# Will this change to a Trainium2 kernel pass its check?

The kernel runs 4 model parts in a row (falcon, t5enc, olmo, t5dec) on the 8 cores of one Trainium2 chip. It is written with Tile and Bass and kept as a source tree under src/, which a build step joins into one file. The check builds it, runs it in the instruction-level simulator with the race detector on, and compares the outputs with a reference. The source before the change passes.

## The change

~~~diff
--- a/src/t5dec/layer.py
+++ b/src/t5dec/layer.py
@@ -37,14 +37,14 @@
         [self.x] = x.tiles
         own_columns(self, "vector", self.xs[:], self.x)
         self_attention(self, WARM_K, WARM_S, WARM_V)
-        self.stream(gate_up(self, 0) + gate_up(self, 1), behind=self.ex.last_send, desc=BUSY, name="t5dec_up")
+        share_tiles(self, (0, 1))
         memory_units(self, UNITS_B)
-        share_tiles(self)
+        share_tiles(self, (2, 3))
         self._project_self()
     def cross_attention(self):
         self.ex.settle("shared")
-        loads = gate_up(self, 2) + gate_up(self, 3) + down(self, DOWN_AHEAD)
-        self.stream(loads, behind=self.ex.arrived["q1"], desc=FREE, name="t5dec_up2")
+        loads = [load for n in range(4) for load in gate_up(self, n)] + down(self, DOWN_AHEAD)
+        self.stream(loads, behind=self.ex.arrived["q1"], desc=FREE, name="t5dec_up")
         cross_attention(self)
         self.keep_warm(WARM_MIX2, 3)
         x2n, copied = self._project_cross()
--- a/src/t5dec/memory.py
+++ b/src/t5dec/memory.py
@@ -10,11 +10,11 @@
         ps, cut = st.bank(6 + part, [P, 8, P], BF, f"mps{n}{part}"), range(8 * part, 8 * part + 8)
         out, blocks = memT[:, cut.start : cut.stop, :], [slots[:, i, :] for i in cut]
         st.transpose(ps, out, blocks, (("dve", 0), ("act", 5)))
-def share_tiles(st):
-    for n in range(OWN_TILES):
+def share_tiles(st, own):
+    for n in own:
         src, dst = st.memT[n][:], st.memT[OWN_TILES + n][:]
         st.ex.send(f"mem{n}", lambda rank: [(ALL_ENGINES, src, [(rank ^ 1, dst)])], settle="shared", apart=True)
-    for n in range(OWN_TILES):
+    for n in own:
         st.ex.arrive(f"mem{n}", [st.memT[OWN_TILES + n]])
 def k_unit(st, j):
     ps = st.bank("units", [P, 2, P], name=f"kps{j}")
--- a/src/t5dec/self_attention.py
+++ b/src/t5dec/self_attention.py
@@ -105,5 +105,5 @@
     pT, rq = self_v(st, 2, lambda: self_probT(st, prob, sums))
     st.keep_warm(warm_v, bank=0)
     mix = self_mix(st, pT, rq)
-    gather_slots(st.ex, "mix1", st.mix1_all, mix)
+    gather_slots(st.ex, "mix1", st.mix1_all, mix, settle="shared")
 
~~~

## Review

The diff moves half of share_tiles ahead of memory_units and changes the stream of gate_up loads. What does src/t5dec/layer.py order around share_tiles, the stream of gate_up and the settle call?

~~~text
$ cat -n src/t5dec/layer.py | sed -n '1,74p'
1	from src.common.exchange import gather_slots
2	from src.common.handover import own_columns
3	from src.common.hw import KD, P
4	from src.common.program import Layer
5	from src.common.stream import BUSY, FREE
6	from src.t5dec.config import (
7	    DOWN_AHEAD, DOWN_BEHIND, T, UNITS_A, UNITS_B, UNITS_C, WARM_K, WARM_MIX2, WARM_S, WARM_U2, WARM_V, half,
8	)
9	from src.t5dec.cross_attention import cross_attention
10	from src.t5dec.ffn import hidden_tiles, output, slots_part
11	from src.t5dec.memory import memory_units, share_tiles
12	from src.t5dec.plan import (
13	    PLAN, SLOTS, attention_tiles, down, first_loads, gate_up, landing_tiles, more_loads, projection_loads,
14	)
15	from src.t5dec.project import gained, project_residual, residual_by_token, send_square_sums
16	from src.t5dec.self_attention import gains, self_attention
17	class Decoder(Layer):
18	    covers = True
19	    def __init__(self, program, ins, out):
20	        super().__init__(program, ins, out, PLAN)
21	    def load_first(self):
22	        self.stream(first_loads(self), desc=BUSY, name="t5dec_first")
23	    def load_more(self, behind):
24	        self.stream(projection_loads(self), behind=behind, desc=BUSY, name="t5dec_qkv")
25	    def load_rest(self, behind):
26	        self.stream(more_loads(self), behind=behind, desc=BUSY, name="t5dec_more")
27	    def begin(self, part):
28	        if part == 0:
29	            attention_tiles(self)
30	        memory_units(self, UNITS_A[part])
31	        if part == 1:
32	            gains(self, "g_a", [P, KD], "o (p k) -> o k p", 5)
33	    def exchange(self):
34	        landing_tiles(self)
35	        return self.block(SLOTS)
36	    def self_attention(self, x):
37	        [self.x] = x.tiles
38	        own_columns(self, "vector", self.xs[:], self.x)
39	        self_attention(self, WARM_K, WARM_S, WARM_V)
40	        self.stream(gate_up(self, 0) + gate_up(self, 1), behind=self.ex.last_send, desc=BUSY, name="t5dec_up")
41	        memory_units(self, UNITS_B)
42	        share_tiles(self)
43	        self._project_self()
44	    def cross_attention(self):
45	        self.ex.settle("shared")
46	        loads = gate_up(self, 2) + gate_up(self, 3) + down(self, DOWN_AHEAD)
47	        self.stream(loads, behind=self.ex.arrived["q1"], desc=FREE, name="t5dec_up2")
48	        cross_attention(self)
49	        self.keep_warm(WARM_MIX2, 3)
50	        x2n, copied = self._project_cross()
51	        self.stream(down(self, DOWN_BEHIND), behind=copied, desc=FREE, name="t5dec_down")
52	        self.keep_warm(WARM_U2, 3)
53	        return x2n
54	    def feed_forward(self, x2n):
55	        hidden_tiles(self)
56	        output(self, x2n)
57	    def _project_self(self):
58	        def send(m, u):
59	            if m == 1:
60	                gather_slots(self.ex, "u1", self.u1_all, u)
61	        x0g = gained(self, "x0g", self.xsT, self.g_c)
62	        parts = [(slice(0, T), lambda k: self.mix1_all[:, k, :])]
63	        self.x1, sq = project_residual(self, "o", "wo", parts, self.xsT, x0g, self.g_c, (2, 3), send)
64	        memory_units(self, UNITS_C[0])
65	        send_square_sums(self, "o", sq, 4, "q1", self.rows1)
66	        gained(self, "x1g", self.x1, self.g_m)
67	        memory_units(self, UNITS_C[1])
68	    def _project_cross(self):
69	        def send(m, u):
70	            gather_slots(self.ex, f"u2{m}", slots_part(self.u2_all, m), u[:, m, :])
71	        parts = [(half(a), lambda k, a=a: self.mix2_all[:, a, k, :]) for a in range(2)]
72	        x2, sq = project_residual(self, "co", "wco", parts, self.x1, self.x1g, self.g_m, (2, 4), send)
73	        send_square_sums(self, "co", sq, 5, "q2", self.rows2)
74	        return residual_by_token(self, x2, (0, 1))
~~~

layer.py line 1 imports from src/common/exchange.py, likely the home of send, arrive and settle. How does send count semaphores, and what does the settle name do when several sends share it?

~~~text
$ cat -n src/common/exchange.py | sed -n '1,80p'
1	from contextlib import contextmanager
2	from concourse import bass
3	from src.common.arena import flat
4	from src.common.hw import ENG, N_CORES, WHOLE_CHIP
5	from src.common.routes import arms, engines_to, mask_of
6	COLUMNS = dict(repeat="R p f -> S p R f")
7	ROWS = dict(repeat="R p f -> S (R p) f")
8	SPREAD = dict(repeat="R (i j) f -> S (R i) (j f)", sizes={"i": 16, "j": 8})
9	TO_OWNERS = dict(rearrange="R (S t) c -> S (t R) c")
10	class Group:
11	    def __init__(self, slot):
12	        self.slot, self.due, self.sources = slot, [0] * N_CORES, [[] for _ in range(N_CORES)]
13	class Exchange:
14	    def __init__(self, tc, cc, number):
15	        self.tc, self.nc, self.cc, self.number = tc, tc.nc, cc, number
16	        self._free, self._slots, self._groups, self._due = iter(cc.sems), {}, {}, {}
17	        self.arrived = {}
18	    def slot(self, name):
19	        if name not in self._slots:
20	            self._slots[name] = next(self._free)
21	        return self._slots[name]
22	    def share(self, name, other):
23	        self._slots[name] = self._slots[other]
24	    def _owe(self, name, counts):
25	        due = self._due.setdefault(name, [0] * N_CORES)
26	        for rank, count in counts:
27	            due[rank] += count
28	    def _group(self, name):
29	        if name not in self._groups:
30	            self._groups[name] = Group(self.slot(("settle", name)))
31	        return self._groups[name]
32	    def _key(self, name):
33	        return f"sent{self.number}" + ("" if name is None else f".{name}")
34	    def covered(self, inst, name=None):
35	        reason = "the arrivals cover this core's own block"
36	        self.tc.declare_no_dep(inst.ins, group=self._key(name), reason=reason)
37	        return inst
38	    def broadcast(self, name, dst, src, *, settle=None, **pattern):
39	        group = self._group(settle) if settle else None
40	        count = self.cc.remote_dma_broadcast_einops(
41	            dst, src, remote_sem=self.slot(name), local_sem=group and group.slot, **pattern
42	        )
43	        self._owe(name, [(rank, count) for rank in range(N_CORES)])
44	        for rank in range(N_CORES) if group else ():
45	            group.due[rank] += self.nc.gpsimd.remote_dma_broadcast_local_sem_inc
46	            group.sources[rank].append(src)
47	        for key in (self._key(None), self._key(name)):
48	            self.tc.add_to_no_dep_group(key, self.cc.last_trigger.ins)
49	    def gather(self, name, dst, src, *, settle=None, **pattern):
50	        self.broadcast(name, dst, src, settle=settle, **pattern)
51	        self.arrive(name, [dst])
52	    def _post(self, arm, name, moves, group):
53	        to = [[(*arm.to(rank, engines), dst) for rank, dst in dsts] for engines, _, dsts in moves]
54	        local = group and group.slot
55	        if len(moves) == 1 and len(to[0]) == 1:
56	            (engines, src, _), [[(pnc, rid, dst)]] = moves[0], to
57	            return self.cc.remote_dma(
58	                dst, src, remote_sem=self.slot(name), local_sem=local, pid=pnc, routing_id=rid,
59	                dma_engine_mask=mask_of(engines),
60	            )
61	        return self.cc.remote_dma_fused(
62	            [
63	                bass.RemoteDMATransfer(
64	                    dma_engine_mask=mask_of(engines), srcs=[src],
65	                    dsts=[bass.Dst(dst, rid=rid, pnc=pnc, write_sem=self.slot(name).sem) for pnc, rid, dst in dsts],
66	                )
67	                for (engines, src, _), dsts in zip(moves, to)
68	            ],
69	            local_sem=local,
70	        )
71	    def send(self, name, plan, *, settle=None, apart=False):
72	        group = self._group(settle) if settle else None
73	        plans = [plan(rank) for rank in range(N_CORES)]
74	        for rank, moves in enumerate(plans):
75	            used = [e for lane, _, _ in moves for e in lane]
76	            assert len(used) == len({*used}), (rank, used)
77	            for lane, src, dsts in moves:
78	                self._owe(name, [(to, len(lane)) for to, _ in dsts])
79	                if group:
80	                    group.due[rank] += len(lane)
~~~

What do the remaining lines of src/common/exchange.py, past line 80, say of gathers and settling?

~~~text
$ cat -n src/common/exchange.py | sed -n '81,158p'
81	                    group.sources[rank].append(src)
82	        for arm in arms(self.tc):
83	            if plans[arm.rank]:
84	                sent = self._post(arm, name, plans[arm.rank], group)
85	                if apart:
86	                    self.tc.declare_no_dep(sent.ins, group=self._key(None), reason="it shares no bytes with them")
87	    def deliver(self, name, plan, tiles, **how):
88	        self.send(name, plan, **how)
89	        self.arrive(name, tiles)
90	    @property
91	    def last_send(self):
92	        return self.cc.last_trigger
93	    def arrive(self, name, tiles, *, rank=None, hold=False):
94	        due = self._due[name]
95	        if rank is None:
96	            assert len({*due}) == 1 and due[0], (name, due)
97	        count = due[rank or 0]
98	        marker = self.cc.wait_inc(self.slot(name), count, acquire=[t[:] for t in tiles], block_collective=hold)
99	        if rank is None:
100	            del self._due[name]
101	        self.arrived[name] = marker
102	        return marker
103	    def settle(self, name):
104	        group = self._groups[name]
105	        due, sources = group.due, group.sources
106	        group.due, group.sources = [0] * N_CORES, [[] for _ in range(N_CORES)]
107	        if len({*due}) == 1:
108	            every = []
109	            for ap in (ap for one in sources for ap in one):
110	                if not any(ap is one for one in every):
111	                    every.append(ap)
112	            if due[0]:
113	                self.cc.wait_inc(group.slot, due[0], acquire_for_writing=every, block_collective=True)
114	            return
115	        for arm in arms(self.tc):
116	            if due[arm.rank]:
117	                self.cc.wait_inc(
118	                    group.slot, due[arm.rank], acquire_for_writing=sources[arm.rank], block_collective=True
119	                )
120	    def to_rank0(
121	        self, name, tile, pieces, cuts=((0, N_CORES),), *, store=None, own=False, lanes=None, settle=None,
122	        engines=(ENG.Pool,), last=True,
123	    ):
124	        slot_of = {rank: (name, n) for n, (lo, hi) in enumerate(cuts) for rank in range(lo, hi)}
125	        lanes = lanes or [engines_to(rank, 0) for rank in range(N_CORES)]
126	        group = self._group(settle) if settle else None
127	        senders = range(0 if own else 1, N_CORES)
128	        for rank in senders:
129	            self._owe(slot_of[rank], [(0, len(pieces) * len(lanes[rank]))])
130	            for _, src in pieces if group else ():
131	                group.due[rank] += len(lanes[rank])
132	                group.sources[rank].append(src)
133	        for arm in arms(self.tc, engines):
134	            for cols, src in pieces if arm.rank in senders else ():
135	                move = (lanes[arm.rank], src, [(0, tile[:, arm.rank, cols])])
136	                self._post(arm, slot_of[arm.rank], [move], group)
137	            for n, (lo, hi) in enumerate(cuts) if arm.rank == 0 and last else ():
138	                if any(self._due.get((name, n), ())):
139	                    self.arrive((name, n), [tile[:, lo:hi, :]], rank=0)
140	                if store:
141	                    store(lo, hi)
142	        for n in range(len(cuts)) if last else ():
143	            self._due.pop((name, n), None)
144	    def close(self):
145	        for name in self._groups:
146	            self.settle(name)
147	        assert not self._due, f"never awaited: {self._due}"
148	        assert next(self._free, None) is None, "more slots than names"
149	@contextmanager
150	def opened(program, slots, landings):
151	    tc = program.tc
152	    program.blocks += 1
153	    with tc.collective(replica_groups=WHOLE_CHIP, sems=slots, shared_outs=[t[:] for t in landings]) as cc:
154	        ex = Exchange(tc, cc, program.blocks)
155	        yield ex
156	        ex.close()
157	def gather_slots(ex, name, dst, src, settle=None):
158	    ex.gather(name, flat(dst), flat(src), settle=settle, **SPREAD)
~~~

exchange.py shows that settle waits for group.due on one slot and passes each source as acquire_for_writing, with block_collective=True; close asserts the slot count at line 148. What do memory_units and share_tiles in src/t5dec/memory.py touch?

~~~text
$ cat -n src/t5dec/memory.py | sed -n '1,48p'
1	from src.common.hw import BF, KD, P, tokens
2	from src.common.order import run
3	from src.common.products import evacuate, onto_columns, onto_tokens
4	from src.common.routes import ALL_ENGINES
5	from src.t5dec.config import OWN_TILES
6	from src.t5dec.self_attention import gains, own_x_columns
7	def transpose_mem(st, n):
8	    memT, slots = st.memT[n], st.t[f"mem{n}"][:].rearrange("r (d k) -> r k d", k=KD)
9	    for part in range(2):
10	        ps, cut = st.bank(6 + part, [P, 8, P], BF, f"mps{n}{part}"), range(8 * part, 8 * part + 8)
11	        out, blocks = memT[:, cut.start : cut.stop, :], [slots[:, i, :] for i in cut]
12	        st.transpose(ps, out, blocks, (("dve", 0), ("act", 5)))
13	def share_tiles(st):
14	    for n in range(OWN_TILES):
15	        src, dst = st.memT[n][:], st.memT[OWN_TILES + n][:]
16	        st.ex.send(f"mem{n}", lambda rank: [(ALL_ENGINES, src, [(rank ^ 1, dst)])], settle="shared", apart=True)
17	    for n in range(OWN_TILES):
18	        st.ex.arrive(f"mem{n}", [st.memT[OWN_TILES + n]])
19	def k_unit(st, j):
20	    ps = st.bank("units", [P, 2, P], name=f"kps{j}")
21	    for part in range(2):
22	        for ct in range(2):
23	            pairs = onto_columns(st.wck, st.memT[j], ct, range(8 * part, 8 * part + 8))
24	            st.products(ps[:, ct, :], pairs, first=(part, ct) == (0, 0), last=(part, ct) == (1, 1))
25	    evacuate(st, "act", st.kT[:, :, tokens(j)], ps[:])
26	def v_unit(st, j, parts=(0, 1), bank="units", engine="act"):
27	    if 0 in parts:
28	        st.vps = st.bank(bank, [P, st.v.shape[2]], name=f"vps{j}")
29	    ks = range(0 if 0 in parts else KD // 2, KD if 1 in parts else KD // 2)
30	    pairs = onto_tokens(st.memT[j], st.wcv, ks)
31	    st.products(st.vps[:], pairs, first=0 in parts, last=1 in parts)
32	    if 1 in parts:
33	        evacuate(st, engine, st.v[:, j, :], st.vps[:])
34	def small_gains(st):
35	    gains(st, "g_c", [P, 2], "o (q k) -> o k q", 5)
36	    gains(st, "g_m", [P, 2], "o (q k) -> o k q", 4)
37	def memory_units(st, order):
38	    part = lambda n: lambda j: v_unit(st, j, (n,), 0, "dve")
39	    run(order, {
40	        "T": lambda j: transpose_mem(st, j),
41	        "K": lambda j: k_unit(st, j),
42	        "V": lambda j: v_unit(st, j),
43	        "v": part(0),
44	        "w": part(1),
45	        "*": lambda n: st.keep_warm(n, bank=0),
46	        "X": lambda _: own_x_columns(st),
47	        "G": lambda _: small_gains(st),
48	    })
~~~

The diff adds settle="shared" to the mix1 gather in src/t5dec/self_attention.py, while exchange.py groups local increments by that name. What is the mix source tile, and what precedes the gather at its last line?

~~~text
$ cat -n src/t5dec/self_attention.py | sed -n '40,108p'
40	    ps = st.bank(bank, [P, CW], name="vsps")
41	    st.products(ps[:], onto_tokens(st.hT, st.wv, range(0, KD // 2)), last=False)
42	    result = between()
43	    st.products(ps[:], onto_tokens(st.hT, st.wv, range(KD // 2, KD)), first=False)
44	    evacuate(st, "act", st.tile("vs", [P, CW])[:], ps[:], gain=st.rs1[:])
45	    return result
46	def weight_by_head(st, sums, bank):
47	    nc = st.nc
48	    rinv, rb = st.tile("ss_rinv", [P, HL], F32), st.tile("ss_rb", [P, HL, 32], F32)
49	    nc.vector.reciprocal(rinv[:], sums[:])
50	    nc.vector.tensor_copy(out=rb[:], in_=rinv[:].unsqueeze(2).broadcast_to([P, HL, 32]))
51	    ps = st.bank(bank, [P, T], name="ss_rps")
52	    nc.tensor.transpose(ps[:], rb[:].rearrange("t h i -> t (h i)"), st.consts.identf[:])
53	    rq = st.tile("ss_rq", [P, T], F32)
54	    evacuate(st, "act", rq[:], ps[:])
55	    return rq
56	def self_scores(st):
57	    scores = [st.bank(2 + par, [P, 2, P], name=f"ss{par}") for par in range(2)]
58	    for par in range(2):
59	        open_with_mask(st, scores[par][:], heads=2)
60	    for pair in range(2):
61	        for par in range(2):
62	            rows = half_rows(par)
63	            qk = [(st.qsT[rows, pair, :], st.ksT[rows, pair, :])]
64	            st.products(scores[par][:, pair, :], qk, first=False, last=pair == 1)
65	    return scores
66	def self_softmax(st, scores):
67	    nm, bias, sums = (st.tile(name, [P, HL], F32) for name in ("ss_nm", "ss_bias", "ss_sum"))
68	    prob, scale = st.tile("ss_p", [P, HL, P]), st.scale1[:]
69	    for par in range(2):
70	        of_par = lambda t: t[:].rearrange("p (pair par) -> p par pair", par=2)[:, par, :]
71	        negated_row_max(st, of_par(nm), scores[par][:])
72	        evacuate(st, "dve", of_par(bias), of_par(nm), gain=scale)
73	        for pair in range(2):
74	            h = 2 * pair + par
75	            one = slice(h, h + 1)
76	            exponents(st, prob[:, h, :], scores[par][:, pair, :], scale=scale, bias=bias[:, one], sums=sums[:, one])
77	    return prob, sums
78	def self_probT(st, prob, sums):
79	    rq = weight_by_head(st, sums, 4)
80	    pps = st.bank(5, [P, HL, T], BF, "ss_pps")
81	    for h in (0, 2, 1, 3):
82	        st.nc.tensor.transpose(pps[:, h, :], prob[:, h, :], st.consts.ident[:])
83	    pT = st.tile("ss_pT", [P, HL, T])
84	    evacuate(st, "dve", pT[:], pps[:])
85	    return pT, rq
86	def self_mix(st, pT, rq):
87	    mps = st.bank(4, [P, 2, T], name="ss_mps")
88	    cols = st.vs[:].rearrange("r (h i m) -> r h m i", h=HL, m=2)
89	    for m in range(2):
90	        for h in range(HL):
91	            out = mps[32 * h : 32 * h + 32, m, :]
92	            st.products(out, [(cols[:, h, m, :], pT[:, h, :])], first=m == 0, last=m == 1)
93	    mix = st.tile("ss_mix", [P, 2, T])
94	    times_rows(st, mix[:], mps[:], rq[:])
95	    return mix
96	def self_attention(st, warm_k, warm_s, warm_v):
97	    ssq = x_squares(st)
98	    x_transposed(st)
99	    self_qk(st, "qsT", "wq", 2)
100	    x_scales(st, ssq, 5)
101	    self_qk(st, "ksT", "wk", 3, scaled=True)
102	    st.keep_warm(warm_k, bank=0)
103	    prob, sums = self_softmax(st, self_scores(st))
104	    st.keep_warm(warm_s, bank=0)
105	    pT, rq = self_v(st, 2, lambda: self_probT(st, prob, sums))
106	    st.keep_warm(warm_v, bank=0)
107	    mix = self_mix(st, pT, rq)
108	    gather_slots(st.ex, "mix1", st.mix1_all, mix)
~~~

layer.py imports gate_up, down, SLOTS and landing_tiles from src/t5dec/plan.py. Where does the plan place memT, mix1_all and the gate_up tiles, and how many slots does it reserve?

~~~text
$ cat -n src/t5dec/plan.py | sed -n '1,48p'
1	from src.common.arena import Plan
2	from src.common.hw import CW, D, F32, KD, N_CORES, P
3	from src.common.stream import Load, as_row, weight
4	from src.t5dec.config import FL, HALF, KF, OWN_TILES, RT, S, T
5	PLACES = {
6	    "wq": 104, "wk": 112, "wv": 120, "wck": 128,
7	    "wg0": 104, "wu0": 109, "wg1": 114, "wu1": 119, **{f"cs_p{n}": 124 + 2 * n for n in range(4)},
8	    "cs_pT0": 132, "cs_pT1": 134,
9	    "wcv": 20, "wo": 87, "wcq": 58, "wco": 66, "wd4": 87, "wd5": 89.5, "cs_pT2": 60, "cs_pT3": 62,
10	    **{f"memT{n}": 172 + 4 * n for n in range(RT)}, "wd6": 172, "wd7": 174.5,
11	    **{f"{name}{n}": 177.5 + 0.5 * (3 * n + i) for n in range(5) for i, name in enumerate(("gs", "gl", "us"))},
12	    **{f"mem{n}": 136 + 4 * n for n in range(OWN_TILES)}, "wg2": 136, "wu2": 141, "wg3": 146, "wu3": 151,
13	    **{f"wd{n}": 156 + 2.5 * n for n in range(4)},
14	    "g_a_row": 84, "g_c_row": 84, "g_m_row": 84.5,
15	    "mix1_all": 0, "u1_all": 4, "mix2_all": 8, "u2_all": 12, "outg": 16, "hid_all": 74,
16	    "kT": 28, "hT": 40, "v": 44,
17	}
18	SHELVES = ((48, 58), (166, 172), (96, 104))
19	PLAN = Plan(PLACES, SHELVES, dict(units=(1, 0)))
20	SLOTS = 3 + 4 + 1 + 5 + 4 + 1 + 2
21	def landing_tiles(st):
22	    slots = [KD, T]
23	    st.make(dict(mix1_all=slots, u1_all=slots, u2_all=slots, mix2_all=[2, KD, HALF], hid_all=[KF, T]))
24	    st.tiles(("rows1", "rows2"), [N_CORES, T], F32)
25	    st.arriving = st.lands(st.mix1_all, st.u1_all, st.u2_all, st.mix2_all, st.hid_all, st.rows1, st.rows2)
26	    st.lands(*st.memT[OWN_TILES:], st.tile("outg", [P, N_CORES, CW]))
27	def attention_tiles(st):
28	    st.memT = st.numbered("memT", RT, [P, KD, P])
29	    st.make(dict(xs=[CW], kT=[2, S], v=[RT, CW]))
30	def row(st, name, n):
31	    return [as_row(st.tile(f"{name}_row", [1, n]), st.ins[name][:])]
32	def square(st, name):
33	    return [weight(st, name, [P, KD, CW], name[0] + "_" + name[1:])]
34	def memory(st, n):
35	    return [Load(st.tile(f"mem{n}", [P, D]), st.ins["mem"][P * n : P * n + P, :])]
36	def gate_up(st, n):
37	    cut = slice(4 * n, 4 * n + 4)
38	    parts = (("wg", "w_gate"), ("wu", "w_up"))
39	    return [weight(st, f"{t}{n}", [P, 4, FL], src, cut=cut) for t, src in parts]
40	def down(st, parts):
41	    return [weight(st, f"wd{n}", [P, 5, CW], "w_down", cut=slice(5 * n, 5 * n + 5)) for n in parts]
42	def first_loads(st):
43	    return row(st, "g_a", D) + memory(st, 0) + square(st, "wck") + memory(st, 1)
44	def projection_loads(st):
45	    return square(st, "wq") + square(st, "wk") + square(st, "wv")
46	def more_loads(st):
47	    loads = memory(st, 2) + row(st, "g_c", CW) + row(st, "g_m", CW) + square(st, "wcv")
48	    return loads + memory(st, 3) + square(st, "wo") + square(st, "wcq") + square(st, "wco")
~~~

layer.py calls self.stream with behind and desc. What does src/common/stream.py do with those two arguments, and on which queue does it issue the loads?

~~~text
$ cat -n src/common/stream.py | sed -n '1,54p'
1	from src.common.hw import P
2	from src.common.order import hold_back
3	SEMS = 16
4	BUSY, FREE = 2048, 8192
5	class Load:
6	    def __init__(self, tile, src, out=None, queue="sync"):
7	        self.tile, self.src, self.out, self.queue = tile, src, tile[:] if out is None else out, queue
8	def by_partition(src):
9	    return src.rearrange("(p k) n -> p k n", p=P)
10	def by_tile(src):
11	    return src.rearrange("(k p) n -> p k n", p=P)
12	def weight(layer, name, shape, src, rows=by_partition, cut=None):
13	    whole = rows(layer.ins[src][:, :])
14	    return Load(layer.tile(name, shape), whole if cut is None else whole[:, cut, :])
15	def in_cuts(tile, src, cuts):
16	    return [Load(tile, src[:, lo:hi], tile[:, lo:hi]) for lo, hi in cuts]
17	def as_row(tile, src):
18	    return Load(tile, src.rearrange("(o c) -> o c", o=1))
19	def on_all(tile, src):
20	    return Load(tile, src.unsqueeze(0).broadcast_to((P, src.shape[0])))
21	class Section:
22	    def __init__(self, ins):
23	        self.ins = ins
24	class Stream:
25	    def __init__(self, tc):
26	        self.tc, self.nc, self.turn = tc, tc.nc, 0
27	        self.sems, self.seen = [tc.alloc_semaphore(f"stream{n}") for n in range(SEMS)], {}
28	    def _turns(self, loads, together):
29	        turns, count = [], {}
30	        for n in range(len(loads)):
31	            sem = self.sems[(self.turn + (0 if together else n)) % SEMS]
32	            count[sem.name] = count.get(sem.name, 0) + 16
33	            turns.append((sem, count[sem.name]))
34	        self.turn += 1 if together else len(loads)
35	        return [turns[-1]] * len(loads) if together else turns
36	    def __call__(self, loads, *, behind=None, in_flight=SEMS, desc=None, together=False, name="loads"):
37	        turns, done = self._turns(loads, together), {}
38	        for load, turn in zip(loads, turns):
39	            tile = load.tile.tensor.name
40	            assert self.seen.setdefault(tile, loads) is loads, f"{tile} is in two lists: its parts would load in turn"
41	            done.setdefault(turn, []).append(load.tile)
42	        with self.tc.tile_critical(done=done, name=name):
43	            section = self.tc.active_crit_inst
44	            for n, (load, (sem, _)) in enumerate(zip(loads, turns)):
45	                queue = getattr(self.nc, load.queue)
46	                if n >= in_flight and not together:
47	                    queue.wait_ge(*turns[n - in_flight])
48	                how = {} if desc is None else {"max_dma_last_dim": desc}
49	                queue.dma_start(out=load.out, in_=load.src, **how).then_inc(sem, 16)
50	        if behind is not None:
51	            hold_back(self.tc, section, behind, "leave the DMA engines to the exchange")
52	        return Section(section)
53	    def plain(self, queue, dst, src):
54	        return getattr(self.nc, queue).dma_start(dst, src)
~~~

stream.py spreads loads over 16 semaphores and hands the section to hold_back; plan.py places wg0 to wu1 at 104 to 124. Candidate hazards: memT0 or memT1 sent before written, stream semaphores, the shared count. What do UNITS_A, UNITS_B, UNITS_C and DOWN_AHEAD contain?

~~~text
$ cat -n src/t5dec/config.py | sed -n '1,38p'
1	from src.common.hw import ALL8, CW, N_CORES, P
2	T = 128
3	S = 1024
4	HD = 64
5	HL = CW // HD
6	FF = 5120
7	FL = FF // N_CORES
8	KF = FF // P
9	RT = S // P
10	OWN_TILES = RT // 2
11	HALF = T // 2
12	EPS = 1e-06
13	def input_shard_spec():
14	    cols = (None, ALL8)
15	    return {
16	        "w_q": cols,
17	        "w_k": cols,
18	        "w_v": cols,
19	        "w_o": cols,
20	        "w_cq": cols,
21	        "w_ck": cols,
22	        "w_cv": cols,
23	        "w_co": cols,
24	        "w_gate": cols,
25	        "w_up": cols,
26	        "w_down": cols,
27	        "mem": ("hbm", None),
28	        "g_c": (ALL8,),
29	        "g_m": (ALL8,),
30	    }
31	UNITS_A = ("T0", "T1 K0 K1")
32	UNITS_B = "X0 T2 K2 V0 G0 V1 T3 V2"
33	UNITS_C = ("K3", "K4 K5 V3 K6 V4 V5 K7")
34	UNITS_X = ("v6 w6", "v7 w7", "", "")
35	WARM_K, WARM_S, WARM_V, WARM_MIX2, WARM_U2 = 1, 5, 2, 13, 7
36	DOWN_AHEAD, DOWN_BEHIND = (0, 1, 2), (3, 4, 5, 6, 7)
37	def half(a):
38	    return slice(HALF * a, HALF * a + HALF)
~~~

config.py shows UNITS_A transposes memT0 and memT1, UNITS_B memT2 and memT3; DOWN_AHEAD is 0, 1, 2. plan.py gives addresses and takes Plan from src/common/arena.py. How does the arena decide that two tiles may overlap?

~~~text
$ cat -n src/common/arena.py | sed -n '1,80p'
1	from src.common.hw import BF, F32, P, size_of, width
2	KB = 1024
3	SBUF_BYTES = 212_832
4	CONST_BYTES = 2_112
5	TOP = SBUF_BYTES - CONST_BYTES
6	BANKS, BANK_BYTES = 8, 2048
7	LINE = 32
8	def at_kb(kb):
9	    at = int(kb * KB)
10	    assert at == kb * KB and at % LINE == 0, kb
11	    return at
12	def lines(size):
13	    return -(-size // LINE) * LINE
14	class Arena:
15	    def __init__(self, sbuf, psum):
16	        self.sbuf, self.psum, self.rooms = sbuf, psum, []
17	    def tile(self, name, shape, dtype, at, limit=TOP):
18	        size = width(shape, dtype)
19	        assert 0 <= at and at + size <= limit, f"{name}: {at} + {size} is beyond {limit}"
20	        return self.sbuf.tile(list(shape), dtype, name=name, offset=at)
21	    def bank(self, index, shape=(P, 512), dtype=F32, name="bank"):
22	        assert 0 <= index and index * BANK_BYTES + width(shape, dtype) <= BANKS * BANK_BYTES, (name, index)
23	        return self.psum.tile(list(shape), dtype, name=name, offset=index * BANK_BYTES)
24	    def close(self):
25	        for room in self.rooms:
26	            stale = room.places.keys() - room.taken
27	            assert not stale, f"places that nobody took: {sorted(stale)}"
28	class Ring:
29	    def __init__(self, members):
30	        self.members, self.turn = list(members), -1
31	    def next(self):
32	        self.turn = (self.turn + 1) % len(self.members)
33	        return self.members[self.turn]
34	class Plan:
35	    def __init__(self, places, shelves=(), rings=None):
36	        self.places, self.shelves, self.rings = places, shelves, rings or {}
37	        for lo, hi in shelves:
38	            assert at_kb(lo) < at_kb(hi) <= TOP, (lo, hi)
39	class Room:
40	    def __init__(self, arena, plan):
41	        self.arena, self.plan, self.places = arena, plan, plan.places
42	        self.shelves = [[at_kb(lo), at_kb(hi)] for lo, hi in plan.shelves]
43	        self.rings = {name: Ring(banks) for name, banks in plan.rings.items()}
44	        self.shelved, self.turns, self.taken = {}, {}, set()
45	        arena.rooms.append(self)
46	    def _shelve(self, name, size):
47	        for shelf in self.shelves:
48	            if shelf[0] + size <= shelf[1]:
49	                shelf[0] += size
50	                return shelf[0] - size
51	        raise AssertionError(f"no shelf has {size} bytes for {name}: {self.shelves}")
52	    def tile(self, name, shape, dtype=BF, *, place=None, plus=0, bufs=1):
53	        size, key = lines(width(shape, dtype)), place or name
54	        self.taken.add(key)
55	        if key in self.places:
56	            at = at_kb(self.places[key]) + plus
57	            for lo, hi in self.plan.shelves:
58	                assert at + bufs * size <= at_kb(lo) or at >= at_kb(hi), f"{name} reaches into the shelf {lo}..{hi}"
59	        else:
60	            if key not in self.shelved:
61	                self.shelved[key] = self._shelve(key, bufs * size)
62	            at = self.shelved[key]
63	        if bufs > 1:
64	            at += self.turns.setdefault(key, Ring(range(bufs))).next() * size
65	        return self.arena.tile(name, shape, dtype, at)
66	    def bank(self, key, shape=(P, 512), dtype=F32, name=None):
67	        index = self.rings[key].next() if key in self.rings else key
68	        return self.arena.bank(index, shape, dtype, name or f"bank{index}")
69	def view(tile, offset, shape, dtype=BF):
70	    unit, size = size_of(tile.dtype), width([P, *shape], dtype)
71	    assert offset % unit == 0 and size % unit == 0, (offset, size)
72	    part = tile[:, offset // unit : (offset + size) // unit]
73	    if dtype != tile.dtype:
74	        part = part.bitcast(dtype)
75	    if len(shape) == 1:
76	        return part
77	    names = "abcd"[: len(shape)]
78	    return part.rearrange(f"p ({' '.join(names)}) -> p {' '.join(names)}", **dict(zip(names[1:], shape[1:])))
79	def flat(ap, keep=1):
80	    names = "abcdef"[: len(ap.shape)]
~~~

exchange.py calls wait_inc on cc, and remote_dma, remote_dma_fused and the broadcast there with local_sem. Where in lib/concourse are these defined, so that the meaning of local_sem, acquire_for_writing and block_collective can be read?

~~~text
$ grep -rnE 'def (remote_dma|wait_inc|remote_dma_broadcast_einops|remote_dma_fused|_trigger|last_trigger|declare_no_dep|collective|tile_critical)|remote_dma_broadcast_local_sem_inc|acquire_for_writing' lib/concourse
(library or docs, not printed)
~~~

Grep pointed to lib/concourse/tile.py lines 629 to 801 for wait_inc and the collective text. What do those lines rule about a send's local semaphore?

~~~text
$ cat -n lib/concourse/tile.py | sed -n '615,694p'
(library or docs, not printed)
~~~

tile.py showed that with local_sem Tile does not follow the send's completion, so the settle wait has to guard ss_mix. The writers of ss_mix before settle are still open: arena.py shows shelved tiles get distinct bytes per key within one Room, but Room.tile accepts place=, which lets two names share one key and its bytes. Which tiles in src use place=, and where do ss_mix and mix1_all occur?

~~~text
$ grep -rnE 'place=|ss_mix|mix1_all|SwitchCoreId|rebase|tc\.If|tc\.Switch' src
src/common/arena.py:52:    def tile(self, name, shape, dtype=BF, *, place=None, plus=0, bufs=1):
src/common/routes.py:43:    for arm in tc.SwitchCoreId(list(engines), n=ARMS):
src/common/planner.py:121:        return self.tile(name, shape, dtype, place=place, plus=plus, bufs=bufs)
src/t5dec/self_attention.py:93:    mix = st.tile("ss_mix", [P, 2, T])
src/t5dec/self_attention.py:108:    gather_slots(st.ex, "mix1", st.mix1_all, mix)
src/t5dec/layer.py:62:        parts = [(slice(0, T), lambda k: self.mix1_all[:, k, :])]
src/t5dec/plan.py:15:    "mix1_all": 0, "u1_all": 4, "mix2_all": 8, "u2_all": 12, "outg": 16, "hid_all": 74,
src/t5dec/plan.py:23:    st.make(dict(mix1_all=slots, u1_all=slots, u2_all=slots, mix2_all=[2, KD, HALF], hid_all=[KF, T]))
src/t5dec/plan.py:25:    st.arriving = st.lands(st.mix1_all, st.u1_all, st.u2_all, st.mix2_all, st.hid_all, st.rows1, st.rows2)
src/t5dec/cross_attention.py:54:def cross_mix(st, a, par, bank=None):
src/t5dec/cross_attention.py:90:    cross_mix(st, 0, 0, 7)
src/t5dec/cross_attention.py:92:    cross_mix(st, 0, 1)
src/t5dec/cross_attention.py:94:    cross_mix(st, 1, 0, 3)
src/t5dec/cross_attention.py:96:    cross_mix(st, 1, 1)
~~~

The grep shows one creation of ss_mix and no shared place in t5dec. Does the changed kernel pass the check?

## Verdict

1. The change sends memT0 and memT1 before UNITS_B, memT2 and memT3 after it, counts mix1 in "shared", and loads all gate and up tiles in one stream behind q1.
2. Early sends: config.py line 31 transposes T0 and T1 in UNITS_A; T2 and T3 are in UNITS_B, before the second half. Each memory name has its own slot.
3. ss_mix: with local_sem, Tile no longer tracks the send's completion (tile.py 632 to 641), so settle has to guard its bytes. It is shelved under its own key (arena.py 46 to 62), and grep shows one creation and no shared place in t5dec, so nothing in t5dec writes those bytes between the send and settle.
4. Count: exchange.py 44 to 46 and 80 add the broadcast and send increments; settle waits once for the sum, after all five sends. Slot names stay the same.
5. Loads: wg0 to wu1 at 104 to 124 overlay wq, wk and wv; cs_p0 starts at 124. Eleven loads stay below 16 semaphores and the turns are unchanged.
6. Likely passes.

Forecast: passes.

## The check

~~~text
tile_stack_falcon_t5_olmo_t5dec_b.py: 49 modules, 3275 lines
Relative error of output 0 in the simulator: 4.741e-03
Relative error of output 1 in the simulator: 6.352e-03
Relative error of output 2 in the simulator: 7.200e-03
Relative error of output 3 in the simulator: 8.178e-03
1 passed
~~~

## What the pass rests on

The changed kernel passed. The safety that the change newly needs is the mix1 part of the settle count, since Tile does not follow the completion of a send with local_sem. What does lib/concourse say of SemaphoreRace?

~~~text
$ grep -rnE 'SemaphoreRace|semaphore race|race on (a )?semaphore' lib/concourse
(library or docs, not printed)
~~~

tile.py lines 655 to 665 named open_sends.py for the refusal of a schedule that has a REBASE ahead of the wait, the next run's excepted. Where does that pass decide which sends are still open, and where does it raise a refusal?

~~~text
$ grep -rnE 'def |remote_dma_broadcast_local_sem_inc|always_assert|raise' lib/concourse/open_sends.py
(library or docs, not printed)
~~~

The grep pointed to lib/concourse/open_sends.py line 563 for resets under sends and line 621 for refusal. Is a wait for too few counts refused there when no reset stands between the send and the end of the kernel?

~~~text
$ cat -n lib/concourse/open_sends.py | sed -n '563,642p'
(library or docs, not printed)
~~~

race_detector.pyi line 42 names SemaphoreRace as a kind of RaceCondition. What do lines 1 to 75 of lib/concourse/race_detector.pyi say of when it is raised?

~~~text
$ cat -n lib/concourse/race_detector.pyi | sed -n '1,75p'
(library or docs, not printed)
~~~

The open_sends.py lines look for resets on the paths and the stub names SemaphoreRace without its rule, so an undercount is likely not refused there. The patch drops the mix1 increment from the sum that settle("shared") awaits. Does the race detector report a wait that different increments can meet?

mix1 and the four memory sends raise one local slot, and the changed kernel is safe because settle waits for the sum of all five, so no subset can meet it. Line 45 of src/common/exchange.py puts the broadcast's part into that sum. Without it for "shared", the wait asks for the four memory sends' counts alone while mix1 still raises the slot. Increments of mix1 can then stand in for those of a memory send, which no order prevents, so the race detector should report SemaphoreRace on the Pool wait.

~~~diff
--- a/src/common/exchange.py
+++ b/src/common/exchange.py
@@ -42,7 +42,7 @@
         )
         self._owe(name, [(rank, count) for rank in range(N_CORES)])
         for rank in range(N_CORES) if group else ():
-            group.due[rank] += self.nc.gpsimd.remote_dma_broadcast_local_sem_inc
+            group.due[rank] += 0 if settle == "shared" else self.nc.gpsimd.remote_dma_broadcast_local_sem_inc
             group.sources[rank].append(src)
         for key in (self._key(None), self._key(name)):
             self.tc.add_to_no_dep_group(key, self.cc.last_trigger.ins)
~~~

semaphore race: the build should succeed, and in the run the detector should raise SemaphoreRace on the Pool wait of settle("shared"), because mix1's local increments can make up the count of an unfinished memory send.

~~~text
tile_stack_falcon_t5_olmo_t5dec_b.py: 49 modules, 3275 lines
E   concourse.bass_interp.WorkerRaceCondition: Worker process crashed during simulation: 1 (exit code 1), 2 (exit code 1), 3 (exit code 1), 4 (exit code 1), 5 (exit code 1), 6 (exit code 1), 7 (exit code 1), 8 (exit code 1)
E   Worker 1 raised bass_rust.SemaphoreRace: Pool (I-55344) waits for semaphore $138 collective_17_88 >= 144, which can be met by Pool (I-20453) (incremented it to 96), Pool (I-20460) (incremented it to 112), Pool (I-20717) (incremented it to 128), Pool (I-21123) (incremented it to 144) and also by Pool (I-20460) (incremented it to 112), Pool (I-20717) (incremented it to 128), Pool (I-21123) (incremented it to 144), Pool (I-21380) (incremented it to 160): on hardware the wait may pass after either.
E   (The other workers' errors are in this exception's `raised`, and on stderr.)
1 failed
~~~

## Why

The change puts mix1, sent from ss_mix, on the local slot of the group "shared" beside the four memory sends. In src/common/exchange.py, broadcast line 45 and send line 80 add each send's part to group.due, and settle waits for the sum. With mix1's part left out, the run failed on all eight workers: Worker 1's SemaphoreRace names a Pool wait for collective_17_88 >= 144, which increments to 96 through 144, or those to 112 through 160, can meet. That isolates the count; the split of share_tiles, the merged stream and the bytes of ss_mix were not tested separately. In these runs the kernel passed where settle("shared") awaited the sum of all sends that raise its slot, and failed where that sum left one out.

Read before the verdict: src/t5dec/layer.py:1-74, src/common/exchange.py:1-80, src/common/exchange.py:81-158, src/t5dec/memory.py:1-48, src/t5dec/self_attention.py:40-108, src/t5dec/plan.py:1-48, src/common/stream.py:1-54, src/t5dec/config.py:1-38, src/common/arena.py:1-80, lib/concourse/tile.py:615-694.
